# Will this change to a Trainium2 kernel pass its check?

The kernel runs 3 model parts in a row (pythia, phi, minicpm) on the 8 cores of one Trainium2 chip. It is written with Tile and Bass and kept as a source tree under src/, which a build step joins into one file. The check builds it, runs it in the instruction-level simulator with the race detector on, and compares the outputs with a reference. The source before the change passes.

## The change

~~~diff
--- a/src/main.py
+++ b/src/main.py
@@ -16,7 +16,8 @@
     "phi.up pythia.last_stores pythia.end",
     "phi.qkv minicpm.hand minicpm.fetch",
     "minicpm.cache phi.down",
-    "phi.second minicpm.prepare phi.second",
+    "phi.second minicpm.prepare",
+    "minicpm.early phi.values",
     "phi.third minicpm.turn phi.third minicpm.ask phi.third minicpm.ask phi.third",
     "minicpm.keys phi.third minicpm.keys phi.third minicpm.keys minicpm.keys",
     "phi.reopen minicpm.score",
--- a/src/minicpm/front.py
+++ b/src/minicpm/front.py
@@ -5,15 +5,14 @@
 from src.minicpm.cache import early_latents, new_latent, new_latent_rows, rot_evacuations, rot_transposes
 from src.minicpm.config import B, BL, C, EPS, HE, HL, HQ, KV, Q, QW, ROT, ROW
 from src.minicpm.constants import fills, late_constants, new_latent_constants, rope_constants
-from src.minicpm.loads import cache, rope_keys_of_all, w_o, w_uv
+from src.minicpm.loads import w_o, w_uv
 def transpose_x(k):
     for half in range(2):
         out = k.whole16("x", half)[:, 0 : 10 * B].rearrange("p (t b) -> p t b", b=B)
         tiles = slice(10 * half, 10 * half + 10)
-        last = turn(k, [(out[:, t, :], k.x[:, 10 * half + t :: KD]) for t in range(10)], k.ident[0:B, 0:B])
+        turn(k, [(out[:, t, :], k.x[:, 10 * half + t :: KD]) for t in range(10)], k.ident[0:B, 0:B])
         gain = k.gat[:, tiles].unsqueeze(2).to_broadcast([P, 10, B])
         k.mul("v", k.xt[:, tiles, :], out, gain)
-    return last
 def rms_of_x(k):
     k.act.activation(k.sqjunk[:], k.x[:], ACT.Square, accum_out=k.ssum[:])
     inverse_rms(k, k.ra[:], k.ssum[:], D, EPS)
@@ -68,8 +67,8 @@
     new_latent_constants(k)
     late_constants(k)
 def turn_x(k):
-    x_is_here = transpose_x(k)
-    k.stream.run("minicpm_cache", [*rope_keys_of_all(k), *cache(k, 1), *cache(k, 2)], x_is_here)
+    k.stream.run("minicpm_w_uv", [w_uv(k)])
+    transpose_x(k)
     rms_of_x(k)
 def ask(k):
     project_queries(k, range(KD))
@@ -81,7 +80,7 @@
     absorb_w_uk(k)
     send_queries(k)
 def keys(k):
-    k.stream.run("minicpm_more_cache", [*cache(k, 3), w_uv(k), w_o(k)])
+    k.stream.run("minicpm_w_o", [w_o(k)])
     rot_transposes(k, 0)
     rot_evacuations(k, 0, "va")
     yield
--- a/src/minicpm/layer.py
+++ b/src/minicpm/layer.py
@@ -5,7 +5,7 @@
 from src.minicpm.constants import pad_w_q
 from src.minicpm.ffn import ffn
 from src.minicpm.front import ask, keys, prepare, turn_x
-from src.minicpm.loads import cache as cache_loads, query_weights, vectors, w_q
+from src.minicpm.loads import cache as cache_loads, query_weights, rope_keys_of_all, vectors, w_q
 from src.minicpm.mix import mix, x2
 def hand(k):
     pad_w_q(k, 0)
@@ -14,15 +14,16 @@
     pad_w_q(k, 1)
     k.stream.run("minicpm_vectors", [*vectors(k), *w_q(k, 1)])
 def cache(k):
-    k.stream.run("minicpm_cache0", cache_loads(k, 0))
+    k.stream.run("minicpm_cache", cache_loads(k, 0, 1))
+def early(k):
+    k.stream.run("minicpm_early", [*rope_keys_of_all(k), *cache_loads(k, 2, 3)], k.xch.triggers[-1])
 class MiniCPM(Layer):
     NAME = "minicpm"
     TILES, BANKS, SHARDS, WARM = plan.TILES, plan.BANKS, config.SHARDS, config.WARM
     ASK_FLOWS, FLOWS = config.ASK_FLOWS, config.FLOWS
     STAGES = {
-        "hand": hand, "fetch": fetch, "cache": cache, "prepare": prepare, "turn": turn_x, "ask": ask, "keys": keys,
-        "score": score, "more": more, "context": context_stage, "mix": mix, "x2": x2,
-        "ffn": ffn,
+        "hand": hand, "fetch": fetch, "cache": cache, "prepare": prepare, "early": early, "turn": turn_x, "ask": ask,
+        "keys": keys, "score": score, "more": more, "context": context_stage, "mix": mix, "x2": x2, "ffn": ffn,
     }
     def start(self):
         self.banks = [self.bank("whole", [P, BANK], at=n) for n in range(8)]
--- a/src/minicpm/loads.py
+++ b/src/minicpm/loads.py
@@ -33,8 +33,8 @@
     return [*w_q(k, 0), w_uk, w_kv]
 def rope_keys_of_all(k):
     return [rope_keys(k, 0), rope_keys(k, 1)]
-def cache(k, i):
-    return [latents(k, i)]
+def cache(k, *sequences):
+    return [latents(k, i) for i in sequences]
 def w_uv(k):
     flat = lambda ap: ap.rearrange("p k h e -> p k (h e)")
     return load(k.wuv, (flat(k.wuv[:]), flat(k.ins["w_uv"].rearrange("(p k) h e -> p k h e", p=P))))
--- a/src/minicpm/plan.py
+++ b/src/minicpm/plan.py
@@ -7,9 +7,9 @@
     **Q.tiles("wq", lambda n: [P, n * QW + WINDOW], lambda load: "fetch ask" if load else "hand ask"),
     "wkv": held([P, KD, KV], "hand ask"),
     "wuk": held([P, 2, HL * HE], "hand prepare"),
-    **{f"lat{i}": held([P, ST, C], ("cache", "turn", "turn", "keys")[i] + " context") for i in range(BL)},
-    **{f"rot{n}": held([P, 32, ROT], "turn keys") for n in range(2)},
-    "wuv": held([P, 2, H, HE], "keys mix"),
+    **{f"lat{i}": held([P, ST, C], ("cache", "cache", "early", "early")[i] + " context") for i in range(BL)},
+    **{f"rot{n}": held([P, 32, ROT], "early keys") for n in range(2)},
+    "wuv": held([P, 2, H, HE], "turn mix"),
     "wo": held([P, 4, 5, NL], "keys x2"),
     **GATE_UP.tiles(
         "wg", lambda n: [P, 2, n, FL], lambda load: ("score", "more", "context", "context", "mix")[load] + " ffn"
--- a/src/phi/down.py
+++ b/src/phi/down.py
@@ -88,7 +88,7 @@
     project_qk(k, 1, *range(4))
     hand_ahead(k)
     project_qk(k, 1, 4)
-    yield
+def values(k):
     finish_qk(k, 1)
     project_v(k, 1, 0, 20)
     finish_v(k, 1)
--- a/src/phi/layer.py
+++ b/src/phi/layer.py
@@ -1,7 +1,7 @@
 from src.common.layer import Layer
 from src.phi import config, plan
 from src.phi.config import EARLY
-from src.phi.down import down, last, leave, second, third
+from src.phi.down import down, last, leave, second, third, values
 from src.phi.loads import early_weights, first_weights, vectors
 from src.phi.out import end, reopen, rows_leave, stores
 from src.phi.qkv import qkv
@@ -23,7 +23,8 @@
     STAGES = {
         "fetch": fetch, "hand": hand, "begin": begin, "lift": lift, "up": up,
         "qkv": qkv, "down": down,
-        "second": second, "third": third, "last": last, "leave": leave, "out0": rows_leave(0), "out1": rows_leave(1),
+        "second": second, "values": values, "third": third, "last": last, "leave": leave,
+        "out0": rows_leave(0), "out1": rows_leave(1),
         "reopen": reopen, "settled": end, "stores": stores,
         "end": end,
         **{f"early{n}": early(n) for n in range(len(EARLY))},
--- a/src/phi/plan.py
+++ b/src/phi/plan.py
@@ -8,7 +8,7 @@
 TILES = {
     **UP.tiles("wup", lambda n: [P, n, FL], lambda load: f"{came(load)} up"),
     **QKV.tiles("wqk", lambda n: [P, 2, n, NL], lambda load: f"{came(len(UP) + load)} second"),
-    **QKV.tiles("wv", lambda n: [P, n, NL], "begin second"),
+    **QKV.tiles("wv", lambda n: [P, n, NL], "begin values"),
     **{f"wda{j}": held([P, CUT], ("begin" if j < DOWN_EARLY else "up") + " third") for j in range(JT)},
     **{f"wdb{j}": held([P, D - CUT], ("begin" if j < DOWN_EARLY else "up") + " last") for j in range(JT)},
     **{f"woa{j}": held([P, CUT], "qkv third") for j in range(MIXED)},
@@ -18,17 +18,17 @@
     "gbf": held([P, KD, 2], "begin up", F32),
     "bout": held([P, 2, NL], "begin"),
     "bsum": held([P, NL], "begin down", F32),
-    "bqkv": held([P, 3, NL], "begin second"),
+    "bqkv": held([P, 3, NL], "begin values"),
     "bup": held([P, JT], "hand begin"),
     "bupf": held([P, JT], "begin down", F32),
     "up_bias": held([P, JT], "qkv down", F32),
     "cos": held([P, TT, ROT], "hand up"),
     "sin": held([P, TT, ROT], "hand up"),
-    "cos2": held([P, TT, 2, ROT], "up second", F32),
-    "sin2": held([P, TT, 2, ROT], "up second", F32),
+    "cos2": held([P, TT, 2, ROT], "up values", F32),
+    "sin2": held([P, TT, 2, ROT], "up values", F32),
     **{f"x{tt}": held([P, D], "hand lift") for tt in range(TT)},
     "xg": held([P, KD, TT, P + 2], "begin up"),
-    "hT": held([P, KD, T], "up second"),
+    "hT": held([P, KD, T], "up values"),
     "stats": held([P, TT, KS, 6], "begin lift", F32),
     "mv": held([P, TT, 2], "lift", F32),
     "factors": held([P, 2, TT], "lift", F32),
@@ -38,9 +38,9 @@
     "scaled": held([P, KC, T], "up", F32),
     **{f"saved{n}": held([P, JT // 2, TT, P + 2], ("up qkv", "up down")[n], F32) for n in range(2)},
     **{f"hid{tt}": held([P, JT, P], ("qkv down", "qkv last")[tt]) for tt in range(TT)},
-    "full": held([P, 2, NL], "qkv second", F32),
-    "turn_a": held([P, 2 * HL, 2 * ROT], "qkv second", F32),
-    "turn_b": held([P, 2 * HL, 2 * ROT], "qkv second", F32),
+    "full": held([P, 2, NL], "qkv values", F32),
+    "turn_a": held([P, 2 * HL, 2 * ROT], "qkv values", F32),
+    "turn_b": held([P, 2 * HL, 2 * ROT], "qkv values", F32),
     "qk": held([P, TT, 2 * HL, E], "qkv third"),
     "qkT": held([E, 2 * HL, T], "down third"),
     "v": held([P, TT, NL], "qkv third"),
@@ -57,7 +57,7 @@
     **{f"recv{tt}": held([P, CORES, NL], ("third out0", "reopen out1")[tt]) for tt in range(TT)},
     "recv_ahead": held([P, 2, NL], "qkv second"),
     "ahead": held([P, 3 * AHEAD], "down second"),
-    "mine": held([2 * AHEAD, 1, NL], "second"),
+    "mine": held([2 * AHEAD, 1, NL], "second values"),
     "xres": held([P, TT, NL], "begin down"),
     "total": held([P, TT, NL], "down out1", F32),
     **{f"four{tt}": held([P, 4, NL], f"out{tt}") for tt in range(TT)},
~~~

## Review

The diff moves cache loads into a new stage minicpm.early, between prepare and phi.values, and passes k.xch.triggers[-1] to k.stream.run. The first hunk is in src/main.py. What is the full stage order around the changed lines?

~~~text
$ cat -n src/main.py | sed -n '1,80p'
1	from src.common.program import run, shards_of
2	from src.minicpm.layer import MiniCPM
3	from src.phi.layer import Phi
4	from src.pythia.layer import Pythia
5	LAYERS = (Pythia, Phi, MiniCPM)
6	TIMELINE = (
7	    "pythia.head",
8	    "pythia.two",
9	    "pythia.up",
10	    "pythia.rest phi.fetch",
11	    "phi.hand pythia.down0 phi.early0 pythia.down0 phi.early0 pythia.down0 pythia.down0",
12	    "pythia.down1 phi.early1 pythia.down1 phi.early1 pythia.down1 phi.early1 pythia.down1",
13	    "pythia.down2 phi.early2 pythia.down2 pythia.down2 pythia.down2",
14	    "pythia.down3 phi.early3 pythia.down3 pythia.down3 phi.early3" + " pythia.down3" * 5,
15	    "phi.begin pythia.stores phi.lift pythia.last",
16	    "phi.up pythia.last_stores pythia.end",
17	    "phi.qkv minicpm.hand minicpm.fetch",
18	    "minicpm.cache phi.down",
19	    "phi.second minicpm.prepare phi.second",
20	    "phi.third minicpm.turn phi.third minicpm.ask phi.third minicpm.ask phi.third",
21	    "minicpm.keys phi.third minicpm.keys phi.third minicpm.keys minicpm.keys",
22	    "phi.reopen minicpm.score",
23	    "minicpm.more phi.settled",
24	    "minicpm.context",
25	    "minicpm.mix phi.out0 phi.last",
26	    "minicpm.x2 phi.leave phi.out0 minicpm.x2",
27	    "minicpm.ffn phi.stores phi.out1 phi.out1 minicpm.ffn phi.stores minicpm.ffn phi.end",
28	)
29	def input_shard_spec():
30	    return shards_of(LAYERS)
31	def tile_stack_pythia_phi_minicpm_kernel(tc, ins, outs):
32	    run(tc, LAYERS, TIMELINE, ins, outs)
~~~

Lines 6-28 of src/main.py gave the stage order; they did not show how tiles are opened and closed. In the diff minicpm.early calls stream.run with k.xch.triggers[-1]. Where are triggers, stream runs and the after-argument defined and used across src?

~~~text
$ grep -rnE 'triggers|stream\.|def run\(|class Stream|class Exchange|xch\b|def held' src
src/pythia/down.py:54:        k.xch.scatter(g.parts, g.recv[:], g.part[:], "R (S a) f -> S (R a) f", a=TOK)
src/pythia/down.py:56:        k.xch.scatter(g.parts, g.recv[:], g.part[:], "R p (S f) -> S p R f", f=g.w)
src/pythia/down.py:57:    k.xch.arrive(g.parts, g.recv[:])
src/pythia/down.py:70:        k.xch.to_root([(g.sums, g.pieces)], [(g.sums, [g.all])])
src/pythia/down.py:72:    k.xch.store(queue, k.out[g.i * P : (g.i + 1) * P, g.c0 : g.c0 + g.n * CW], g.all)
src/pythia/down.py:83:    k.xch.reader(k.pe.matmul(ps[:], select, g.recv[:], start=False, stop=True))
src/pythia/down.py:101:    k.xch.open(shared, 2 * len(groups), own_barrier=True)
src/pythia/down.py:103:        g.parts, g.sums = k.xch.flow(), k.xch.flow()
src/pythia/down.py:118:    k.xch.settle()
src/pythia/down.py:119:    k.xch.to_root([(g.sums, g.pieces) for g in late], [(g.sums, [g.all]) for g in late])
src/pythia/down.py:121:    k.xch.settle()
src/pythia/down.py:122:    k.xch.close()
src/pythia/layer.py:11:    k.stream.run("pythia_residual", [*residual(k), *last_residual(k)])
src/pythia/mlp.py:23:    k.stream.run("pythia_output_weights", output_weights(k))
src/pythia/attention.py:53:    with k.xch.block([k.mixR[:]], 1, counted=False, own_barrier=True) as xch:
src/pythia/attention.py:55:        xch.swap(xch.flow(), there, here, k.mixR[:])
src/pythia/passes.py:76:    k.stream.run("pythia_front", front(k))
src/pythia/loads.py:21:    own, w_o, loads = (k.xch.rank(k.sp) & 1) * FQ, k.ins["w_o"], []
src/pythia/loads.py:33:    k.xch.rank(k.act)
src/pythia/loads.py:42:    rank = k.xch.rank(k.sp)
src/pythia/loads.py:55:    there, rows = k.xlast[:].rearrange("p j f -> p (j f)"), bass.ds(k.xch.rank(k.sp) * TOK + i * P, TOK)
src/common/reduce.py:2:    k.xch.reader(k.add("v", four, parts[:, 0:4, :], parts[:, 4:8, :]))
src/common/reduce.py:10:        k.xch.reader((k.pe.matmul if group else k.mm)(acc, k.ident[:], parts[:, r, :], **close))
src/common/layer.py:10:        self.stream, self.xch, self.hands = Stream(tc), Exchange(tc, arena), Handshake(tc)
src/common/layer.py:16:        self.stream, self.xch, self.hands = core.stream, core.xch, core.hands
src/common/arena.py:21:def held(shape, life, dtype=BF16, bufs=1):
src/common/stream.py:14:class Stream:
src/common/stream.py:18:    def run(self, name, loads, after=None):
src/common/packing.py:86:def held_at(tiles, step):
src/common/exchange.py:11:class Exchange:
src/common/exchange.py:21:        self.triggers, self.sources, self.told, self.settled = [], [], 0, 0
src/common/exchange.py:38:        self.triggers.append(self.cc.last_trigger)
src/common/exchange.py:47:        return free_of(self.tc, inst, self.triggers, "the arrivals cover the data")
src/common/exchange.py:96:        self.settled, self.sources, self.told = len(self.triggers), [], 0
src/common/exchange.py:98:        broadcasts = len(self.triggers) - self.settled
src/common/exchange.py:112:    flow = k.xch.flow()
src/common/exchange.py:113:    k.xch.scatter(flow, there, here, word, **sizes)
src/common/exchange.py:114:    k.xch.arrive(flow, there)
src/common/exchange.py:116:    flow = k.xch.flow()
src/common/exchange.py:118:        k.xch.gather(flow, there, here, word)
(78 lines in all)
~~~

The grep placed class Stream at src/common/stream.py lines 14-18 and triggers in src/common/exchange.py lines 21-98. Following the stream name of the diff: how does run order its loads, where does after enter, and what semaphore does it use?

~~~text
$ cat -n src/common/stream.py | sed -n '1,60p'
1	from typing import NamedTuple
2	from src.common.arena import held
3	from src.common.order import hold
4	RING, RINGS = 8, 3
5	LANDED = 16
6	class Load(NamedTuple):
7	    tiles: list
8	    pieces: tuple
9	    row: int | None
10	def load(tiles, *pieces, row=None):
11	    return Load(tiles if isinstance(tiles, list) else [tiles], pieces, row)
12	def one_each(tiles, source):
13	    return [load(tile, (tile[:], source(n))) for n, tile in enumerate(tiles)]
14	class Stream:
15	    def __init__(self, tc):
16	        self.tc, self.queue = tc, tc.nc.sync
17	        self.rings = [[tc.alloc_semaphore(f"ring{r}_{i}") for i in range(RING)] for r in range(RINGS)]
18	    def run(self, name, loads, after=None):
19	        done, issued = {}, []
20	        sems, landed = self.rings.pop(0), [0] * RING
21	        self.rings.append(sems)
22	        with self.tc.tile_critical(name=name, done=done):
23	            if after is not None:
24	                hold(self.tc, self.tc.active_crit_inst, after, "stream gate")
25	            for n, (tiles, pieces, row) in enumerate(loads):
26	                slot = n % RING
27	                if len(issued) >= RING:
28	                    self.queue.wait_ge(*issued[-RING])
29	                for there, source in pieces:
30	                    sent = self.queue.dma_start(out=there, in_=source, max_dma_last_dim=row)
31	                    sent.then_inc(sems[slot], LANDED)
32	                    landed[slot] += LANDED
33	                issued.append((sems[slot], landed[slot]))
34	                done[issued[-1]] = tiles
35	class Chunks:
36	    def __init__(self, *cuts):
37	        self.cuts = cuts
38	    @classmethod
39	    def every(cls, n, total):
40	        return cls(*((t, t + n) for t in range(0, total, n)))
41	    def __len__(self):
42	        return len(self.cuts)
43	    def find(self, t):
44	        return next((n, t - a) for n, (a, b) in enumerate(self.cuts) if a <= t < b)
45	    def of(self, tiles, t, dim=1):
46	        n, at = self.find(t)
47	        return tiles[n][(slice(None),) * dim + (at,)]
48	    def tiles(self, name, shape, life, **kw):
49	        lives = life if callable(life) else lambda n: life
50	        return {f"{name}{n}": held(shape(b - a), lives(n), **kw) for n, (a, b) in enumerate(self.cuts)}
51	    def loads(self, tiles, pieces, which=None, row=None):
52	        which = range(len(self.cuts)) if which is None else which
53	        return [load(tiles[n], *pieces(tiles[n], *self.cuts[n]), row=row) for n in which]
54	def apart(queue, *pieces):
55	    for there, source in pieces:
56	        queue.dma_start(out=there, in_=source)
57	def row(vector):
58	    return vector.unsqueeze(0)
59	def rows_by_partition(source, n):
60	    return source.rearrange("(p t) f -> p t f", t=n)
~~~

The same grep also placed the append to triggers at src/common/exchange.py line 38. Following xch.triggers of the diff: which instruction is the last trigger, and what do the exchange waits count?

~~~text
$ cat -n src/common/exchange.py | sed -n '1,80p'
1	from contextlib import contextmanager
2	from concourse import bass
3	from src.common.base import CORES, ENG, GROUPS
4	from src.common.order import free_of, hold
5	from src.common.routes import arms
6	class Flow:
7	    def __init__(self, slot):
8	        self.slot = slot
9	        self.broadcast = 0
10	        self.pieces = 0
11	class Exchange:
12	    def __init__(self, tc, arena):
13	        self.tc, self.nc, self.arena, self.cc, self.ranks = tc, tc.nc, arena, None, {}
14	    def open(self, shared, flows, counted=True, own_barrier=False):
15	        self.collective = self.tc.collective(
16	            replica_groups=GROUPS, shared_outs=shared, sems=flows + counted, alternate_barrier_sems=own_barrier
17	        )
18	        self.cc = self.collective.__enter__()
19	        self.slots = list(self.cc.sems)
20	        self.sent = self.slots.pop() if counted else None
21	        self.triggers, self.sources, self.told, self.settled = [], [], 0, 0
22	    def close(self):
23	        assert not self.slots, "flows of the block that nothing uses"
24	        for view in self.sources:
25	            self.arena.check_view(view)
26	        self.collective.__exit__(None, None, None)
27	    @contextmanager
28	    def block(self, shared, flows, **kind):
29	        self.open(shared, flows, **kind)
30	        yield self
31	        self.close()
32	    def flow(self):
33	        return Flow(self.slots.pop(0))
34	    def _broadcast(self, flow, there, here, **word):
35	        flow.broadcast += self.cc.remote_dma_broadcast_einops(
36	            there, here, remote_sem=flow.slot, local_sem=self.sent, **word
37	        )
38	        self.triggers.append(self.cc.last_trigger)
39	        self.sources.append(here)
40	    def scatter(self, flow, there, here, word, **sizes):
41	        self._broadcast(flow, there, here, rearrange=word, sizes=sizes)
42	    def gather(self, flow, there, here, word, **sizes):
43	        self._broadcast(flow, there, here, repeat=word, sizes=sizes)
44	    def arrive(self, flow, *buffers):
45	        self.cc.wait_inc(flow.slot, flow.broadcast, acquire=list(buffers))
46	    def reader(self, inst):
47	        return free_of(self.tc, inst, self.triggers, "the arrivals cover the data")
48	    def _send(self, flow, there, here, arm, target):
49	        self.cc.remote_dma(
50	            there, here, remote_sem=flow.slot, local_sem=self.sent, pid=arm.chip[target].pnc,
51	            routing_id=arm.chip[target].rid, dma_engine_mask=arm.mask(arm.rank, target),
52	        )
53	    def swap(self, flow, there, here, shared):
54	        for arm in arms(self.tc, ENG.Pool):
55	            other = arm.rank ^ 1
56	            self._send(flow, there(arm.rank), here(arm.rank), arm, other)
57	            self.cc.wait_inc(flow.slot, arm.engines(other, arm.rank), acquire=[shared])
58	    def to_root(self, sends, arrived=()):
59	        self.sources += [here for _, pieces in sends for _, here in pieces(0)]
60	        for arm in arms(self.tc, ENG.Pool):
61	            for flow, pieces in sends if arm.rank else ():
62	                for there, here in pieces(arm.rank):
63	                    self._send(flow, there, here, arm, 0)
64	        for flow, pieces in sends:
65	            flow.pieces += len(pieces(0))
66	            self.told += len(pieces(0))
67	        for arm in arms(self.tc, ENG.Pool) if arrived else ():
68	            for flow, buffers in arrived if arm.rank == 0 else ():
69	                self.cc.wait_inc(flow.slot, flow.pieces * arm.arrivals(), acquire=buffers)
70	    def all_to_root(self, flow, pieces, masks, arrived):
71	        self.sources += [here for _, here in pieces(0)]
72	        union = 0
73	        for mask in masks:
74	            union |= mask
75	        for arm in arms(self.tc, ENG.Pool):
76	            root = arm.chip[0]
77	            transfers = [
78	                bass.RemoteDMATransfer(
79	                    dma_engine_mask=mask, srcs=[bass.Src(here)],
80	                    dsts=[bass.Dst(there, rid=root.rid, pnc=root.pnc, write_sem=flow.slot.sem)],
~~~

Stream.run at src/common/stream.py lines 18-34 rotates three rings and puts hold on the critical before its loads; exchange.py line 38 appends cc.last_trigger after each broadcast, though its engine was not shown. Following the hunks on src/phi/down.py: what do second and the new values do, and which broadcast is triggers[-1] when minicpm.early runs?

~~~text
$ cat -n src/phi/down.py | sed -n '20,98p'
20	def mixed(k, tt, chunks):
21	    of = lambda j, c: columns(k.woa, k.wob, j, c)
22	    for c in chunks:
23	        for j in range(2):
24	            k.mm(k.down_acc[tt, c][:], k.mixT[tt][:, j, :], of(j, c), stop=False)
25	    for c, half in zip(chunks, HALF):
26	        k.mm(k.down_acc[tt, c][:], k.mixT[tt][half, 2, :], of(2, c)[half])
27	def take_out(k, tt, c, letter):
28	    k.copy(letter, k.partial[tt][:, c * CW : (c + 1) * CW], k.down_acc[tt, c][:])
29	def by_core(tile):
30	    return tile[:].rearrange("p (s n) -> p s n", s=CORES)
31	def prepare_residual(k):
32	    for tt in range(TT):
33	        add_residual(k, k.total[:, tt, :], k.xres[:, tt, :], k.bsum[:])
34	    k.pool.memset(k.ahead[:], 0.0)
35	    selection(k, k.ahead[:, AHEAD : 2 * AHEAD], k.ident[:].rearrange("p (b a) -> p a b", a=AHEAD))
36	def send_ahead(k):
37	    rows = k.heir.x.shape[0]
38	    all_to_all(k, k.recv_ahead[:], by_core(k.partial[0])[0:rows], "R (h a) S n -> S (R a) h n", a=AHEAD)
39	def hand_ahead(k):
40	    rows = k.heir.x.shape[0]
41	    acc = k.bank("ahead", [rows, NL])
42	    for h in range(2):
43	        select = k.ahead[:, AHEAD * (1 - h) : AHEAD * (1 - h) + rows]
44	        k.xch.reader(k.mm(acc[:], select, k.recv_ahead[:, h, :], start=h == 0, stop=h == 1))
45	    k.add("v", k.mine[:, 0, :], acc[:], k.total[0:rows, 0, :])
46	    hand_on(k, k.xch.flow(), k.heir.x[:], k.mine[:])
47	    k.copy("p", k.heir.xs[:], k.mine[:, 0, :])
48	def send_partial(k, tt):
49	    all_to_all(k, k.recv[tt][:], by_core(k.partial[tt]), "R p S n -> S p R n")
50	def reduce_partial(k, tt):
51	    tree_sum(k, k.rows_of[tt].mine[:, 0, :], k.recv[tt][:], k.four[tt][:], k.two[tt][:], k.total[:, tt, :])
52	def down(k):
53	    prepare_residual(k)
54	    open_down(k, 0, range(CHUNKS))
55	    each = lambda j, *chunks: [hidden(k, 0, c, j, j + 1) for c in chunks or range(CHUNKS)]
56	    each(0, 0, 1, 2)
57	    transpose_qk(k, 0)
58	    each(0, 3, 4)
59	    each(1, 0, 1)
60	    scores(k, 0)
61	    for pair in range(2):
62	        row_max(k, 0, pair)
63	        exponentiate(k, 0, pair)
64	    k.act.preload_act_table_set("gelu_apprx_tanh_and_others")
65	    finish_up(k, 5, 7)
66	    each(1, 2, 3, 4)
67	    each(2)
68	    each(3)
69	    transpose_p(k, 0, 0, "v")
70	    transpose_p(k, 0, 1, "v")
71	    each(4, 0, 1, 2)
72	    mix_values(k, 0)
73	    finish_up(k, 7, JT)
74	    each(4, 3, 4)
75	    each(5, 0, 1, 2)
76	    transpose_mix(k, 0, "v")
77	    each(5, 3, 4)
78	    each(6)
79	    each(7)
80	    for chunks in PAIRED:
81	        for c in chunks:
82	            hidden(k, 0, c, 8, JT)
83	        mixed(k, 0, chunks)
84	        for c in chunks:
85	            take_out(k, 0, c, "va"[c % 2])
86	    send_ahead(k)
87	def second(k):
88	    project_qk(k, 1, *range(4))
89	    hand_ahead(k)
90	    project_qk(k, 1, 4)
91	    yield
92	    finish_qk(k, 1)
93	    project_v(k, 1, 0, 20)
94	    finish_v(k, 1)
95	    k.xch.settle()
96	    k.xch.close()
97	def third(k):
98	    k.xch.open([k.recv[0][:], *k.heir.asked()], 1 + k.heir.ASK_FLOWS)
~~~

The exchange grep result named lines 96-118 of src/common/exchange.py, where triggers is counted in settle and flows are made. Since the diff reads triggers[-1]: what do settle and the helpers there wait for?

~~~text
$ cat -n src/common/exchange.py | sed -n '80,126p'
80	                    dsts=[bass.Dst(there, rid=root.rid, pnc=root.pnc, write_sem=flow.slot.sem)],
81	                )
82	                for mask, (there, here) in zip(masks, pieces(arm.rank))
83	            ]
84	            self.cc.remote_dma_fused(transfers, local_sem=self.sent)
85	            if arm.rank == 0:
86	                self.cc.wait_inc(flow.slot, CORES * sum(mask.bit_count() for mask in masks), acquire=[arrived])
87	            self._settle(arm, union.bit_count())
88	    def settle(self):
89	        if self.told:
90	            for arm in arms(self.tc, ENG.Pool):
91	                self._settle(arm)
92	        else:
93	            self._settle(None)
94	        for view in self.sources:
95	            self.arena.check_view(view)
96	        self.settled, self.sources, self.told = len(self.triggers), [], 0
97	    def _settle(self, arm, more=0):
98	        broadcasts = len(self.triggers) - self.settled
99	        count = broadcasts * self.nc.gpsimd.remote_dma_broadcast_local_sem_inc + more
100	        count += self.told * arm.engines(arm.rank, 0) if self.told and arm.rank else 0
101	        if count:
102	            self.cc.wait_inc(self.sent, count, acquire_for_writing=self.sources, block_collective=True)
103	    def rank(self, queue):
104	        if queue not in self.ranks:
105	            self.ranks[queue] = queue.partition_id()
106	        return self.ranks[queue]
107	    def store(self, queue, out, here, after=None):
108	        inst = queue.dma_start(out=out, in_=here, cond=self.rank(queue) == 0)
109	        if after is not None:
110	            hold(self.tc, inst.ins, after, "a store that is not urgent")
111	def all_to_all(k, there, here, word, **sizes):
112	    flow = k.xch.flow()
113	    k.xch.scatter(flow, there, here, word, **sizes)
114	    k.xch.arrive(flow, there)
115	def all_gather(k, whole, parts, word):
116	    flow = k.xch.flow()
117	    for there, here in parts:
118	        k.xch.gather(flow, there, here, word)
119	    k.xch.arrive(flow, whole)
120	def hand_on(k, flow, x, mine):
121	    chunks = mine.shape[1]
122	    k.xch.gather(flow, x.rearrange("p (c r f) -> p c r f", c=chunks, r=CORES), mine, "R p c f -> S p c R f")
123	    k.xch.arrive(flow, x)
124	class Rows:
125	    def __init__(self, tile, chunks):
126	        self.tile = tile
~~~

The stream lines call hold from src/common/order.py, and exchange.py line 4 also imports free_of from it. Which definitions and which callers of hold, free_of, collective blocks and stream.run does src hold, so that the gate on the critical can be judged?

~~~text
$ grep -rnE 'hold\(|free_of\(|xch\.(open|close|settle|block|gather|scatter|arrive)|stream\.run|add_dep|all_gather|hand_ahead|gathered' src
src/pythia/down.py:54:        k.xch.scatter(g.parts, g.recv[:], g.part[:], "R (S a) f -> S (R a) f", a=TOK)
src/pythia/down.py:56:        k.xch.scatter(g.parts, g.recv[:], g.part[:], "R p (S f) -> S p R f", f=g.w)
src/pythia/down.py:57:    k.xch.arrive(g.parts, g.recv[:])
src/pythia/down.py:101:    k.xch.open(shared, 2 * len(groups), own_barrier=True)
src/pythia/down.py:118:    k.xch.settle()
src/pythia/down.py:121:    k.xch.settle()
src/pythia/down.py:122:    k.xch.close()
src/pythia/layer.py:11:    k.stream.run("pythia_residual", [*residual(k), *last_residual(k)])
src/pythia/mlp.py:23:    k.stream.run("pythia_output_weights", output_weights(k))
src/pythia/attention.py:53:    with k.xch.block([k.mixR[:]], 1, counted=False, own_barrier=True) as xch:
src/pythia/passes.py:76:    k.stream.run("pythia_front", front(k))
src/common/stream.py:24:                hold(self.tc, self.tc.active_crit_inst, after, "stream gate")
src/common/order.py:2:def hold(tc, inst, after, reason):
src/common/order.py:5:def free_of(tc, inst, others, reason):
src/common/exchange.py:47:        return free_of(self.tc, inst, self.triggers, "the arrivals cover the data")
src/common/exchange.py:110:            hold(self.tc, inst.ins, after, "a store that is not urgent")
src/common/exchange.py:113:    k.xch.scatter(flow, there, here, word, **sizes)
src/common/exchange.py:114:    k.xch.arrive(flow, there)
src/common/exchange.py:115:def all_gather(k, whole, parts, word):
src/common/exchange.py:118:        k.xch.gather(flow, there, here, word)
src/common/exchange.py:119:    k.xch.arrive(flow, whole)
src/common/exchange.py:122:    k.xch.gather(flow, x.rearrange("p (c r f) -> p c r f", c=chunks, r=CORES), mine, "R p c f -> S p c R f")
src/common/exchange.py:123:    k.xch.arrive(flow, x)
src/phi/down.py:39:def hand_ahead(k):
src/phi/down.py:89:    hand_ahead(k)
src/phi/down.py:95:    k.xch.settle()
src/phi/down.py:96:    k.xch.close()
src/phi/down.py:98:    k.xch.open([k.recv[0][:], *k.heir.asked()], 1 + k.heir.ASK_FLOWS)
src/phi/layer.py:10:    k.stream.run("phi_first", first_weights(k))
src/phi/layer.py:12:    k.stream.run("phi_vectors", vectors(k))
src/phi/layer.py:18:            k.stream.run(f"phi_early{n}_{i}", [one], k.xch.triggers[-1] if k.xch.triggers else None)
src/phi/up.py:66:    k.stream.run("phi_down_weights", [*residual(k), *w_v(k), *w_down(k, 0, DOWN_EARLY)])
src/phi/up.py:83:    k.stream.run("phi_more_down_weights", w_down(k, DOWN_EARLY, JT))
src/phi/qkv.py:31:    k.xch.open([k.recv_ahead[:], k.heir.x[:]], AHEAD_FLOWS)
src/phi/qkv.py:32:    k.stream.run("phi_w_o", w_o(k))
src/phi/out.py:14:    k.xch.settle()
src/phi/out.py:15:    k.xch.close()
src/phi/out.py:16:    k.xch.open([k.recv[1][:], *(y[:] for y in k.y), *k.heir.receives()], FLOWS + k.heir.FLOWS)
src/minicpm/mix.py:2:from src.common.exchange import all_gather
src/minicpm/mix.py:22:    all_gather(k, k.mrecv[:], [(k.mrecv[:], k.mixrow[0::8, :])], "R p f -> S (R p) f")
(52 lines in all)
~~~

Lines 87-96 of src/phi/down.py put hand_ahead before the new early stage and settle, close after it; exchange.py lines 94-95 check each view in sources at settle. Hazards: recv_ahead bytes reused inside an open block, mine and partial[0] alive to settle, the gate on the trigger blocking, ring reuse, memory fit, engine order. From held in the diff: how does the arena give bytes to tiles?

~~~text
$ cat -n src/common/arena.py | sed -n '1,80p'
1	from itertools import count, takewhile
2	from typing import NamedTuple
3	from src.common.base import BF16, F32, P
4	from src.common.packing import pack
5	SBUF_BYTES = 207 * 1024
6	BANK_BYTES = 2048
7	ALIGN = 32
8	WIDTH = {BF16: 2, F32: 4}
9	class Held(NamedTuple):
10	    shape: tuple
11	    first: str
12	    last: str
13	    dtype: object
14	    bufs: int
15	    @property
16	    def bytes(self):
17	        n = WIDTH[self.dtype]
18	        for width in self.shape[1:]:
19	            n *= width
20	        return -(-n // ALIGN) * ALIGN * self.bufs
21	def held(shape, life, dtype=BF16, bufs=1):
22	    stages = life.split()
23	    return Held(tuple(shape), stages[0], stages[-1], dtype, bufs)
24	def lives(plans, timeline):
25	    begin, steps = {}, {}
26	    for n, stages in enumerate(timeline):
27	        for stage in stages.split():
28	            begin.setdefault(stage, n)
29	            steps[stage] = n
30	    staged = {stage.split(".")[0] for stage in steps}
31	    out = {}
32	    for owner, (tiles, _) in plans.items():
33	        for name, tile in tiles.items():
34	            ends = (0, len(timeline))
35	            if owner in staged:
36	                ends = begin[f"{owner}.{tile.first}"], steps[f"{owner}.{tile.last}"]
37	            assert ends[0] <= ends[1], f"{owner}.{name} ends before it begins"
38	            out[owner, name] = (tile.bytes, *ends)
39	    return out
40	class Arena:
41	    def __init__(self, ctx, tc, plans, timeline):
42	        self.plans, self.timeline, self.step, self.keys = plans, timeline, 0, {}
43	        self.lives = lives(plans, timeline)
44	        self.at = pack(self.lives, SBUF_BYTES)
45	        self.sbuf = ctx.enter_context(tc.sbuf_pool(name="arena", bufs=1))
46	        self.psum = ctx.enter_context(tc.psum_pool(name="banks", bufs=1))
47	    def check(self, owner, name):
48	        _, first, last = self.lives[owner, name]
49	        assert first <= self.step <= last, f"{owner}.{name} is used in '{self.timeline[self.step]}', outside its life"
50	    def check_view(self, view):
51	        self.check(*self.keys[view.tensor.name])
52	    def tile(self, owner, name):
53	        held, label = self.plans[owner][0][name], f"{owner}_{name}"
54	        at = self.at[owner, name]
55	        tile = self.sbuf.tile(list(held.shape), held.dtype, name=label, tag=label, bufs=held.bufs, offset=at)
56	        self.keys[tile[:].tensor.name] = owner, name
57	        return tile
58	    def finish(self):
59	        unused = set(self.lives) - set(self.keys.values())
60	        assert not unused, f"tiles that nothing names: {sorted(unused)}"
61	    def bank_number(self, owner, purpose, at):
62	        n = self.plans[owner][1][purpose]
63	        for key in at if isinstance(at, list) else [] if at is None else [at]:
64	            n = n[key]
65	        return n
66	    def bank(self, owner, purpose, at, shape, dtype):
67	        n = self.bank_number(owner, purpose, at)
68	        return self.psum.tile(shape, dtype, name=f"{owner}_{purpose}_b{n}", offset=n * BANK_BYTES)
69	class Series:
70	    def __init__(self, scope, name, n):
71	        self.scope, self.name, self.n = scope, name, n
72	    def __len__(self):
73	        return self.n
74	    def __getitem__(self, i):
75	        if not 0 <= i < self.n:
76	            raise IndexError(f"{self.name}{i}")
77	        return getattr(self.scope, f"{self.name}{i}")
78	class Scope:
79	    def __init__(self, arena, owner, outer=None):
80	        self._arena, self._owner, self._outer, self._placed = arena, owner, outer, {}
~~~

The earlier lines did not show bytes given to tiles; the grep for held also named src/common/packing.py line 86, held_at. For the memory-fit hazard and for what lat2, lat3, rot0 and rot1 may cover: by which rule are the tiles placed, and does any rule name blocks or shared outputs?

~~~text
$ cat -n src/common/packing.py | sed -n '1,80p'
1	from bisect import insort
2	from itertools import product
3	from math import exp
4	from random import Random
5	WAYS = ((1536, 4), (1024, 4), (2048, 4), (1024, 3), (1024, 5), (1536, 2), (1536, 6))
6	SEEDS, ROUNDS, HEAT = 3, 1500, 500
7	ORDERS = (
8	    lambda t: (-t[2], t[1], -t[0]),
9	    lambda t: (t[1], -t[2], -t[0]),
10	    lambda t: (t[1] - t[2], t[1], -t[0]),
11	    lambda t: -t[0] * (t[2] - t[1] + 1),
12	    lambda t: -t[0],
13	)
14	def place(tiles, keys, high, capacity):
15	    at, placed = {}, []
16	    for key in keys:
17	        size, first, last = tiles[key]
18	        low, there = 0, None
19	        for start, end, a, b in placed:
20	            if a <= last and first <= b:
21	                if low + size <= start:
22	                    if key not in high:
23	                        break
24	                    if low + size <= capacity:
25	                        there = min(start, capacity) - size
26	                low = max(low, end)
27	        if key in high and low + size <= capacity:
28	            there = capacity - size
29	        at[key] = low if there is None else there
30	        insort(placed, (at[key], at[key] + size, first, last))
31	    return at
32	def bundle(tiles, small):
33	    members = {}
34	    for key, (size, first, last) in tiles.items():
35	        members.setdefault((first, last) if size < small else key, []).append(key)
36	    return {key: (sum(tiles[k][0] for k in of), *tiles[of[0]][1:]) for key, of in members.items()}, members
37	def top(tiles, at):
38	    return max(at[key] + tiles[key][0] for key in at)
39	def clash(tiles, at):
40	    keys = sorted(at, key=lambda k: at[k])
41	    for n, a in enumerate(keys):
42	        for b in keys[n + 1 :]:
43	            if at[b] >= at[a] + tiles[a][0]:
44	                break
45	            if tiles[a][1] <= tiles[b][2] and tiles[b][1] <= tiles[a][2]:
46	                return a, b
47	def anneal(tiles, keys, high, capacity, seed):
48	    random, at = Random(seed), place(tiles, keys, high, capacity)
49	    beyond = {k: max(0, at[k] + tiles[k][0] - capacity) for k in keys}
50	    for n in range(ROUNDS):
51	        total = sum(beyond.values())
52	        if not total:
53	            break
54	        key = random.choice([k for k in keys if beyond[k]] if random.random() < 0.6 else keys)
55	        other, ends = keys, high
56	        if random.random() < 0.25:
57	            ends = high ^ {key}
58	        else:
59	            at_most = keys.index(key) if random.random() < 0.7 else len(keys) - 1
60	            other = [k for k in keys if k != key]
61	            other.insert(random.randrange(at_most + 1), key)
62	        there = place(tiles, other, ends, capacity)
63	        then = {k: max(0, there[k] + tiles[k][0] - capacity) for k in keys}
64	        worse = sum(then.values()) - total
65	        if worse <= 0 or random.random() < exp(-worse / (HEAT * (1 - n / ROUNDS))):
66	            keys, high, at, beyond = other, ends, there, then
67	    return at
68	def pack(tiles, capacity):
69	    low = []
70	    for (small, long), seed in product(WAYS, range(SEEDS)):
71	        bundles, members = bundle(tiles, small)
72	        high = {k for k, (_, first, last) in bundles.items() if last - first < long}
73	        orders = [sorted(bundles, key=lambda k: order(bundles[k])) for order in ORDERS]
74	        best = min(orders, key=lambda keys: top(bundles, place(bundles, keys, high, capacity)))
75	        there = anneal(bundles, best, high, capacity, seed)
76	        low.append(top(bundles, there))
77	        if low[-1] <= capacity:
78	            at = {}
79	            for key, of in members.items():
80	                for k in of:
~~~

Arena.tile gives byte offsets from lives counted in TIMELINE lines, and place lets two tiles share bytes when their line spans do not meet; no rule there names blocks. So after the change recv_ahead, which qkv.py line 31 opens as shared, ends one line before close. Where does the collective in lib treat shared_outs?

~~~text
$ grep -rnE 'shared_outs|block_collective|acquire_for_writing|last_trigger' lib/concourse
(library or docs, not printed)
~~~

The grep did not show the rule for shared_outs until exit; it pointed to lib/concourse/tile.py lines 607-679 and 692-771. Following those: what order does an edge to last_trigger carry?

~~~text
$ cat -n lib/concourse/tile.py | sed -n '588,667p'
(library or docs, not printed)
~~~

Lines 632-640 of lib/concourse/tile.py say an edge to a send with local_sem carries only what that send waited for, except that a dependent on Pool's queue also comes after the send's issue; they did not show how long shared_outs stay bound. The gate therefore rests on mine being written. Following the plan hunks: which tiles still end at second, who uses them, and does partial reach the settle in values?

~~~text
$ grep -rnE 'second"|second values|"partial|partial\{|recv_ahead|wqk|k\.ahead|heir\.|AHEAD_FLOWS|def (finish_qk|project_v|finish_v|project_qk)' src
src/main.py:19:    "phi.second minicpm.prepare phi.second",
src/pythia/down.py:46:            self.all, self.mine = k.heir.x[self.i][:, self.c0 : self.c0 + self.n * CW], k.mine[HANDED.index(m)][:]
src/pythia/plan.py:27:    **QKV.tiles("wqkv", lambda n: [P, 3, n, FQ], "head two"),
src/pythia/loads.py:13:    qkv = QKV.loads(k.wqkv, three)
src/pythia/qkv.py:16:        moving = QKV.of(k.wqkv, t, 2)[:, :, b * 2 * HD : (b + 1) * 2 * HD]
src/phi/down.py:34:    k.pool.memset(k.ahead[:], 0.0)
src/phi/down.py:35:    selection(k, k.ahead[:, AHEAD : 2 * AHEAD], k.ident[:].rearrange("p (b a) -> p a b", a=AHEAD))
src/phi/down.py:37:    rows = k.heir.x.shape[0]
src/phi/down.py:38:    all_to_all(k, k.recv_ahead[:], by_core(k.partial[0])[0:rows], "R (h a) S n -> S (R a) h n", a=AHEAD)
src/phi/down.py:40:    rows = k.heir.x.shape[0]
src/phi/down.py:43:        select = k.ahead[:, AHEAD * (1 - h) : AHEAD * (1 - h) + rows]
src/phi/down.py:44:        k.xch.reader(k.mm(acc[:], select, k.recv_ahead[:, h, :], start=h == 0, stop=h == 1))
src/phi/down.py:46:    hand_on(k, k.xch.flow(), k.heir.x[:], k.mine[:])
src/phi/down.py:47:    k.copy("p", k.heir.xs[:], k.mine[:, 0, :])
src/phi/down.py:98:    k.xch.open([k.recv[0][:], *k.heir.asked()], 1 + k.heir.ASK_FLOWS)
src/phi/down.py:135:        whole_chunks(k, chunks, k.heir.banks)
src/phi/config.py:34:AHEAD_FLOWS = 2
src/phi/layer.py:26:        "second": second, "third": third, "last": last, "leave": leave, "out0": rows_leave(0), "out1": rows_leave(1),
src/phi/plan.py:10:    **QKV.tiles("wqk", lambda n: [P, 2, n, NL], lambda load: f"{came(len(UP) + load)} second"),
src/phi/plan.py:11:    **QKV.tiles("wv", lambda n: [P, n, NL], "begin second"),
src/phi/plan.py:21:    "bqkv": held([P, 3, NL], "begin second"),
src/phi/plan.py:27:    "cos2": held([P, TT, 2, ROT], "up second", F32),
src/phi/plan.py:28:    "sin2": held([P, TT, 2, ROT], "up second", F32),
src/phi/plan.py:31:    "hT": held([P, KD, T], "up second"),
src/phi/plan.py:41:    "full": held([P, 2, NL], "qkv second", F32),
src/phi/plan.py:42:    "turn_a": held([P, 2 * HL, 2 * ROT], "qkv second", F32),
src/phi/plan.py:43:    "turn_b": held([P, 2 * HL, 2 * ROT], "qkv second", F32),
src/phi/plan.py:56:    **{f"partial{tt}": held([P, D], ("down settled", "third end")[tt]) for tt in range(TT)},
src/phi/plan.py:58:    "recv_ahead": held([P, 2, NL], "qkv second"),
src/phi/plan.py:59:    "ahead": held([P, 3 * AHEAD], "down second"),
src/phi/plan.py:60:    "mine": held([2 * AHEAD, 1, NL], "second"),
src/phi/loads.py:25:    one = lambda n: w_up(k, [UP_EARLY + n]) if n < more else QKV.loads(k.wqk, both, [n - more])
src/phi/qkv.py:4:from src.phi.config import AHEAD_FLOWS, HL, KC, NL, QKV, ROT
src/phi/qkv.py:9:def project_qk(k, tt, *chunks):
src/phi/qkv.py:15:                k_product(k, k.qk_acc[tt][:, i, :NL], t, tokens_of(k, t, tt), QKV.of(k.wqk, t, 2)[:, i, :])
src/phi/qkv.py:16:def project_v(k, tt, t0, t1):
src/phi/qkv.py:21:def finish_v(k, tt):
src/phi/qkv.py:23:def finish_qk(k, tt):
src/phi/qkv.py:31:    k.xch.open([k.recv_ahead[:], k.heir.x[:]], AHEAD_FLOWS)
src/phi/out.py:16:    k.xch.open([k.recv[1][:], *(y[:] for y in k.y), *k.heir.receives()], FLOWS + k.heir.FLOWS)
(41 lines in all)
~~~

The last grep showed partial0 held "down settled" (src/phi/plan.py line 56), project_qk reading wqk (qkv.py line 15), and recv_ahead read at down.py line 44. Closed: views checked at settle, and the arrival before recv_ahead is read. Open: the shared_outs rule until exit, the memory fit, the reuse of a ring, and the bodies of finish_qk and project_v. Does the check on the changed kernel settle these open points?

## Verdict

1. The change splits second at its yield, adds a TIMELINE line, and loads rope keys, lat2 and lat3 in that line before finish_qk, settle and close. 2. Sources: settle checks every view in sources (exchange.py 94-95), where each broadcast adds what it reads (line 39). mine now lives "second values"; partial0 lives "down settled" (phi/plan.py 56), and settled is later. Closed. 3. recv_ahead, wqk and ahead still end at second, so pack may put early loads on their bytes. recv_ahead is waited for by arrive (exchange.py 114) and read at down.py 44, before the yield; no later use was found. The rule of Tile for shared_outs until exit was not read: open, likely harmless. 4. Gate: stream.py 24 holds the critical after triggers[-1], the gather of mine (down.py 46, exchange.py 122). An edge to such a send, which has a local_sem, carries only what the send waited for, and on Pool's queue also follows its issue (tile.py 636-640), so no wait on the settle was found that closes a cycle. 5. Rings: stream.py 20-21 rotates three; early likely takes the ring of the query weights, as the second cache load did. How a ring is cleared was not read: open. 6. Memory: four latents and w_uv now live together from the line of phi.third and minicpm.turn on. The sizes were not computed, so out of memory is the heaviest risk and stays open; the change likely fits. No fault was found.

Forecast: passes.

## The check

~~~text
tile_stack_pythia_phi_minicpm.py: 47 modules, 2854 lines
Relative error of output 0 in the simulator: 3.905e-03
Relative error of output 1 in the simulator: 5.795e-03
Relative error of output 2 in the simulator: 7.276e-03
1 passed
~~~

## What the pass rests on

The check passed, so the memory fit, the ring reuse and the shared outputs hold in this kernel; it does not show which line bears it. The extended life of mine keeps the bytes a send reads until settle, which now runs a TIMELINE line later. Does the kernel fail at the build when that extension alone is taken away?

The life "second values" of mine in src/phi/plan.py keeps its bytes until the settle in values, where the local completion of the gather that reads mine is counted. With the life "second", pack is free to give those bytes to a tile of the next TIMELINE line, such as an early load, while the send may still read them. Exchange.settle checks each view in sources through Arena.check_view, so the build should stop with the assertion at src/common/exchange.py line 95 before any bytes are overwritten in a run.

~~~diff
--- a/src/phi/plan.py
+++ b/src/phi/plan.py
@@ -57,7 +57,7 @@
     **{f"recv{tt}": held([P, CORES, NL], ("third out0", "reopen out1")[tt]) for tt in range(TT)},
     "recv_ahead": held([P, 2, NL], "qkv second"),
     "ahead": held([P, 3 * AHEAD], "down second"),
-    "mine": held([2 * AHEAD, 1, NL], "second values"),
+    "mine": held([2 * AHEAD, 1, NL], "second"),
     "xres": held([P, TT, NL], "begin down"),
     "total": held([P, TT, NL], "down out1", F32),
     **{f"four{tt}": held([P, 4, NL], f"out{tt}") for tt in range(TT)},
~~~

Likely refused at the build: an AssertionError from Arena.check saying that phi.mine is used in 'minicpm.early phi.values', outside its life, raised from settle called in values. There should be no simulator run and no output errors.

~~~text
tile_stack_pythia_phi_minicpm.py: 47 modules, 2854 lines
src/main.py:33: in tile_stack_pythia_phi_minicpm_kernel
src/common/program.py:35: in common_program__run
src/common/program.py:23: in run
src/phi/down.py:95: in phi_down__values
src/common/exchange.py:95: in settle
src/common/arena.py:51: in check_view
src/common/arena.py:49: in check
E   AssertionError: phi.mine is used in 'minicpm.early phi.values', outside its life
1 failed
~~~

## Why

The change moves settle and close from phi.second to phi.values, one TIMELINE line later, and src/phi/plan.py lengthens mine, the source of the gather in hand_ahead, to "second values". With mine cut back to "second", the build stopped at src/common/exchange.py line 95 with an AssertionError: phi.mine is used in 'minicpm.early phi.values', outside its life. With the longer life the check passed. The failed run shows the build's life check; it does not show that shorter-lived bytes would be overwritten. The runs do not isolate the stream gate on triggers[-1], the reuse of rings, or the bytes of recv_ahead. In these versions, mine's life reached the line of its settle wherever the check passed, and ended before that line where the build stopped.

Read before the verdict: src/main.py:1-80, src/common/stream.py:1-60, src/common/exchange.py:1-80, src/phi/down.py:20-98, src/common/exchange.py:80-126, src/common/arena.py:1-80, src/common/packing.py:1-80, lib/concourse/tile.py:588-667.
